# Will this change to a Trainium2 kernel pass its check?

The kernel runs 4 model parts in a row (lintf, samvit, mingru, tinystar) on the 8 cores of one Trainium2 chip. It is written with Tile and Bass and kept as a source tree under src/, which a build step joins into one file. The check builds it, runs it in the instruction-level simulator with the race detector on, and compares the outputs with a reference. The source before the change passes.

## The change

~~~diff
--- a/src/lintf/mlp.py
+++ b/src/lintf/mlp.py
@@ -27,6 +27,7 @@
     p.act.engine.preload_act_table(FN.Gelu_apprx_tanh)
     spin(p, 4, 6)
     h2 = norm(p, x1)
+    p.stream.through("s.own", after=h2[0])
     hid = up_gelu(p, t("l.hid"), t("l.h2T"), t("l.up"), t("l.cols"), C.BIAS_UP, (0, 1, 2, 3), h2, [p.stream.mark("l.up0", "l.up1", "l.up2", "l.up3")] * 4)
     steps = [(t("l.hid")[:, j, :], t("l.down")[:, j, :], hid[j], p.stream.mark(f"l.down{j // 8}")) for j in range(16)]
     m = chain(p, bank.ap, [bias_row(p, t("l.rows"), C.ROW_DOWN, ALL, 128)] + steps, bank.free, part="next")
--- a/src/mingru/mlp.py
+++ b/src/mingru/mlp.py
@@ -22,6 +22,7 @@
     xn = p.dve.after(m).scalar_tensor_tensor(t("m.xn2"), residual(p), root[:rows, :], t("m.gm"), ALU.mult, ALU.mult)
     (m,) = turn(p, t("m.xn2"), (0,), (FOUR,), xn)
     h2 = p.dve.after(m).tensor_copy(t("m.h2T"), bf16(p.bank[0])[:, 0 : 4 * rows].rearrange("p (k r) -> p k r", k=4))
+    p.stream.through("t.wv", after=h2)
     hid = []
     for c, (gb, ub) in enumerate(RING):
         for b, w in ((gb, t("m.gate")), (ub, t("m.up"))):
--- a/src/samvit/attend.py
+++ b/src/samvit/attend.py
@@ -47,6 +47,7 @@
     v = chain(p, vb.ap[:, 0:384], rows_by(t("s.hT"), t("s.wv"), slice(0, 384)) + [bias_row(p, t("s.rows"), C.ROW_V, slice(0, 384), 128)])
     v = p.dve.after(v).tensor_copy(t("s.v"), vb.ap[:, 0:384].rearrange("p (h f) -> p h f", h=6))
     vb.free = v
+    p.stream.through("t.kn", after=q)
     return [q, k], v
 def stage(p, side):
     return project(p, norm(p, side))
--- a/src/samvit/mlp.py
+++ b/src/samvit/mlp.py
@@ -44,6 +44,7 @@
     x1 = projected(p, heads)
     spin(p, 4, 6)
     h2, xh = norm(p, x1)
+    p.stream.through("m.wo", after=h2[0])
     hid = up_gelu(p, t("s.hid"), t("s.h2T"), t("s.up"), t("s.cols"), C.BIAS_UP, (0, 1, 6, 7), h2, [p.stream.mark("s.up0", "s.up1", "s.up2")] * 3)
     for c, out in enumerate(halves(p, PARTIAL)):
         steps = [bias_row(p, t("s.half"), C.ROW_DOWN, C.COLS[c], 128)]
--- a/src/schedule.py
+++ b/src/schedule.py
@@ -45,18 +45,18 @@
             nc.gpsimd.remote_dma_hostgen_rebase()
             k, mine = l_attend.stage(p)
             states = exchange.gather(p, "states", t("l.states"), t("l.mine").rearrange("p j f -> p (j f)"), mine)
-            p.stream.through("s.own", after=states.here)
+            p.stream.through("l.down1", after=states.here)
             y = l_mlp.stage(p, l_mix.stage(p, k, states))
             warm.spin(p, 0, 10)
             rows = exchange.swap(p, "rows", t("l.pair")[:, 0, :], t("l.pair")[:, 1, :], y)
-            p.stream.through("t.kn", after=rows.here)
+            p.stream.through("s.up2", after=rows.here)
         with p.section("samvit"):
             s_attend.prepare(p)
             qk, v = s_attend.stage(p, side)
             m_windows.prepare(p)
             mT = s_scores.stage(p, qk, v)
             heads = exchange.swap(p, "heads", t("s.other"), t("s.mT").rearrange("p j r -> p (j r)"), mT)
-            p.stream.through("m.wo", after=heads.here)
+            p.stream.through("s.down1", after=heads.here)
             s_mlp.early(p, mT)
             part = s_mlp.stage(p, heads)
             halves = exchange.scatter(p, "halves", t("s.halves"), t("s.part"), part, "R (m S j) c -> S (R m j) c", m=4, j=4)
@@ -67,29 +67,31 @@
             piece, y1 = m_windows.stage(p, None)
             pieces = exchange.gather(p, "pieces", t("m.pieces"), t("m.piece").rearrange("p k r -> p (k r)"), piece)
             p.stream.through("m.up", after=pieces.here)
-            exchange.to_first(p, "outs", [(p.gathered["y0"], t("l.pair")[:, 1, :]), (p.gathered["y1"], t("m.y1"))], y1)
             warm.spin(p, 1, 9)
             g = m_scan.stage(p, pieces)
             trail = exchange.scatter(p, "trail", t("m.gT"), t("m.g"), g)
-            p.stream.through("t.down", after=trail.here)
+            p.stream.through("m.down", after=trail.here)
             m_mlp.early(p)
             warm.spin(p, 1, 6)
             m_mlp.stage(p, trail)
+            exchange.to_first(p, "outs", [(p.gathered["y0"], t("l.pair")[:, 1, :]), (p.gathered["y1"], t("m.y1"))], y1)
         with p.section("tinystar"):
             t_query.prepare(p)
+            p.stream.through("t.vn")
             q, kv = t_query.stage(p)
+            exchange.gather(p, "y2", p.gathered["y2"], t("m.y2"), None)
             mT = t_attend.stage(p, q, *kv)
             h2 = t_mlp.project(p, mT)
             h2s = exchange.gather(p, "h2s", t("t.h2s"), t("t.h2T").rearrange("p k r -> p (k r)"), h2)
+            warm.spin(p, 6, 8)
             p.stream.hold(h2s.here)
         with tc.If(core == 0):
             outputs.by_rank(p, p.outs[0], p.gathered["y0"])
             outputs.by_fours(p, p.outs[1], p.gathered["y1"], 0, 16, 0)
+            outputs.by_fours(p, p.outs[2], p.gathered["y2"], 7, 3, 0)
+            outputs.by_fours(p, p.outs[2], p.gathered["y2"], 0, 7, 3)
         with p.section("tinystar_mlp"):
             shares = exchange.scatter(p, "shares", t("t.shares"), t("t.part"), t_mlp.stage(p, h2s), "R p (S c) -> S p R c")
-            exchange.gather(p, "y2", p.gathered["y2"], t("m.y2"), None)
             exchange.gather(p, "all", t("t.all"), t("t.y"), t_total.stage(p, shares))
-        outputs.by_fours(p, p.outs[2], p.gathered["y2"], 7, 3, 0)
-        outputs.by_fours(p, p.outs[2], p.gathered["y2"], 0, 7, 3)
         nc.scalar.dma_start(out=p.outs[3], in_=t("t.all").rearrange("p s c -> p (s c)"))
 
--- a/src/tinystar/query.py
+++ b/src/tinystar/query.py
@@ -33,6 +33,7 @@
     m, src = turned(p, t("t.xn")[:, 0:512], REPEATED, 0, xn)
     hT = affine(p, t("t.hT"), src, C.TILES_A, C.GAIN_A, C.BIAS_A, [m, p.cols_t])
     p.bank[0].free = hT
+    p.stream.through("t.down", after=hT)
     q, qb = None, p.bank[1]
     for j in range(6):
         q = chain(p, qb.ap[:, j * B : j * B + B], cols_by(t("t.hT"), t("t.wq"), slice(j * 128, j * 128 + 128)), hT)
--- a/src/tinystar/total.py
+++ b/src/tinystar/total.py
@@ -1,6 +1,8 @@
-from src.common.isa import ALU, X
+from src.common.mm import chain
+from src.tinystar import config as C
 def stage(p, shares):
-    t = p.t
-    m = p.dve.after(shares.there).tensor_reduce(t("t.sum"), t("t.shares").rearrange("p r c -> p c r"), X, ALU.add)
-    return p.dve.after(m).tensor_copy(t("t.y"), t("t.sum"))
+    t, n, bank = p.t, C.TOTAL, p.bank[0]
+    out = bank.ap[:n, 0:n]
+    m = chain(p, out, [(t("ident")[:n, :n], t("t.shares")[:, r, :]) for r in range(8)], [shares.there, bank.free])
+    return p.dve.after(m).tensor_copy(t("t.y"), out)
 
~~~

## Review

The change moves several p.stream.through calls, exchange.gather and to_first calls and rewrites src/tinystar/total.py. src/schedule.py: in what order do the streams and exchanges stand before the change?

~~~text
$ cat -n src/schedule.py | sed -n '1,80p'
1	from contextlib import ExitStack
2	from src.common import consts, exchange, outputs, slots, warm
3	from src.common.program import Program
4	from src.lintf import attend as l_attend
5	from src.lintf import loads as l_loads
6	from src.lintf import mix as l_mix
7	from src.lintf import mlp as l_mlp
8	from src.lintf import plan as l_plan
9	from src.mingru import loads as m_loads
10	from src.mingru import mlp as m_mlp
11	from src.mingru import plan as m_plan
12	from src.mingru import scan as m_scan
13	from src.mingru import windows as m_windows
14	from src.samvit import attend as s_attend
15	from src.samvit import loads as s_loads
16	from src.samvit import mlp as s_mlp
17	from src.samvit import plan as s_plan
18	from src.samvit import scores as s_scores
19	from src.tinystar import attend as t_attend
20	from src.tinystar import keys as t_keys
21	from src.tinystar import loads as t_loads
22	from src.tinystar import mlp as t_mlp
23	from src.tinystar import plan as t_plan
24	from src.tinystar import query as t_query
25	from src.tinystar import total as t_total
26	PLAN = [*consts.PLAN, *slots.PLAN, *l_plan.PLAN, *s_plan.PLAN, *m_plan.PLAN, *t_plan.PLAN]
27	def fill(p, core):
28	    first, second = s_loads.batches(p, core)
29	    m_own, m_late = m_loads.batches(p)
30	    vec, kn, vn, t_first, t_late = t_loads.batches(p, core)
31	    for batches in (first, [kn], second, m_own, m_late, [vec], t_first, [vn], t_late):
32	        p.stream.add(batches)
33	def run(tc, ins, outs):
34	    with ExitStack() as stack, tc.manual_schedule():
35	        p = Program(tc, ins, outs, PLAN, stack)
36	        t, nc = p.t, p.nc
37	        p.stream.add(l_loads.batches(p))
38	        side = nc.vector.snap(nc.vector.partition_id() // 4)
39	        p.gathered = slots.gathered(p)
40	        with p.section("lintf"):
41	            p.stream.through("l.up0")
42	            core = nc.sync.partition_id()
43	            fill(p, core)
44	            consts.make(p)
45	            nc.gpsimd.remote_dma_hostgen_rebase()
46	            k, mine = l_attend.stage(p)
47	            states = exchange.gather(p, "states", t("l.states"), t("l.mine").rearrange("p j f -> p (j f)"), mine)
48	            p.stream.through("s.own", after=states.here)
49	            y = l_mlp.stage(p, l_mix.stage(p, k, states))
50	            warm.spin(p, 0, 10)
51	            rows = exchange.swap(p, "rows", t("l.pair")[:, 0, :], t("l.pair")[:, 1, :], y)
52	            p.stream.through("t.kn", after=rows.here)
53	        with p.section("samvit"):
54	            s_attend.prepare(p)
55	            qk, v = s_attend.stage(p, side)
56	            m_windows.prepare(p)
57	            mT = s_scores.stage(p, qk, v)
58	            heads = exchange.swap(p, "heads", t("s.other"), t("s.mT").rearrange("p j r -> p (j r)"), mT)
59	            p.stream.through("m.wo", after=heads.here)
60	            s_mlp.early(p, mT)
61	            part = s_mlp.stage(p, heads)
62	            halves = exchange.scatter(p, "halves", t("s.halves"), t("s.part"), part, "R (m S j) c -> S (R m j) c", m=4, j=4)
63	            p.stream.through("m.gate", after=halves.here)
64	        with p.section("mingru"):
65	            m_scan.prepare(p)
66	            t_keys.turn(p, range(0, 12), (4, 5, 6, 7), t_keys.double(p))
67	            piece, y1 = m_windows.stage(p, None)
68	            pieces = exchange.gather(p, "pieces", t("m.pieces"), t("m.piece").rearrange("p k r -> p (k r)"), piece)
69	            p.stream.through("m.up", after=pieces.here)
70	            exchange.to_first(p, "outs", [(p.gathered["y0"], t("l.pair")[:, 1, :]), (p.gathered["y1"], t("m.y1"))], y1)
71	            warm.spin(p, 1, 9)
72	            g = m_scan.stage(p, pieces)
73	            trail = exchange.scatter(p, "trail", t("m.gT"), t("m.g"), g)
74	            p.stream.through("t.down", after=trail.here)
75	            m_mlp.early(p)
76	            warm.spin(p, 1, 6)
77	            m_mlp.stage(p, trail)
78	        with p.section("tinystar"):
79	            t_query.prepare(p)
80	            q, kv = t_query.stage(p)
~~~

Lines 41 to 77 show the streams up to trail at 74 and to_first at line 70 before m_scan.stage. All files of src: which files hold the stream, the exchange, the plan and the slots?

~~~text
$ wc -l src/*
    1 src/NAME
  206 src/build.py
   51 src/common/arena.py
   18 src/common/consts.py
    9 src/common/elu.py
   59 src/common/exchange.py
   17 src/common/gelu.py
    8 src/common/isa.py
   38 src/common/lanes.py
   16 src/common/mm.py
   23 src/common/norm.py
    7 src/common/outputs.py
   50 src/common/program.py
   16 src/common/slots.py
   48 src/common/stream.py
   20 src/common/turn.py
   34 src/common/vectors.py
    8 src/common/warm.py
   50 src/lintf/attend.py
    9 src/lintf/config.py
   19 src/lintf/loads.py
   51 src/lintf/mix.py
   33 src/lintf/mlp.py
   36 src/lintf/plan.py
   16 src/main.py
    7 src/mingru/config.py
   15 src/mingru/loads.py
   37 src/mingru/mlp.py
   47 src/mingru/plan.py
   27 src/mingru/scan.py
   29 src/mingru/windows.py
   52 src/samvit/attend.py
   13 src/samvit/config.py
   25 src/samvit/loads.py
   53 src/samvit/mlp.py
   43 src/samvit/plan.py
   48 src/samvit/scores.py
   94 src/schedule.py
   73 src/tinystar/attend.py
   12 src/tinystar/config.py
   15 src/tinystar/keys.py
   42 src/tinystar/loads.py
   31 src/tinystar/mlp.py
   55 src/tinystar/plan.py
   61 src/tinystar/query.py
   11 src/tinystar/residual.py
    5 src/tinystar/total.py
 1638 total
~~~

src/common/stream.py: how does through queue loads, what does its after argument order, and what does hold do?

~~~text
$ cat -n src/common/stream.py | sed -n '1,48p'
1	from src.common.lanes import Mark
2	RING = 24
3	class Batch:
4	    def __init__(self, name, loads, queue="sync"):
5	        self.name, self.loads, self.queue = name, loads, queue
6	class Stream:
7	    def __init__(self, program):
8	        self.nc = program.nc
9	        self.ring = [program.tc.alloc_semaphore(f"load{i}") for i in range(RING)]
10	        self.order, self.issued = [], 0
11	        self.begin()
12	    def begin(self):
13	        self.count, self.live, self.done = [0] * RING, {}, []
14	    def add(self, batches):
15	        self.order += batches
16	    def through(self, name, after=None):
17	        self.hold(after)
18	        while True:
19	            batch = self.order.pop(0)
20	            self.issue(batch)
21	            if batch.name == name:
22	                return
23	    def hold(self, mark):
24	        if mark is not None:
25	            self.nc.sync.wait_ge(mark.sem, mark.count)
26	    def issue(self, batch):
27	        slot = self.issued % RING
28	        self.issued += 1
29	        engine = getattr(self.nc, batch.queue)
30	        if self.count[slot]:
31	            engine.wait_ge(self.ring[slot], self.count[slot])
32	        for dst, src in batch.loads:
33	            engine.dma_start(out=dst, in_=src).then_inc(self.ring[slot], 16)
34	        self.count[slot] += 16 * len(batch.loads)
35	        mark = self.live[batch.name] = Mark(self.ring[slot], self.count[slot])
36	        self.done += [(mark, dst) for dst, _ in batch.loads]
37	        return mark
38	    def move(self, dst, src, ready):
39	        self.nc.scalar.wait_ge(ready.sem, ready.count)
40	        mark = self.issue(Batch("move", [(dst, src)], "scalar"))
41	        self.done.append((mark, src))
42	        return mark
43	    def mark(self, *names):
44	        return [self.live.get(n) for n in names]
45	    def finish(self, done):
46	        for mark, ap in self.done:
47	            t = ap.tensor
48	            done.setdefault((mark.sem, mark.count), []).append(t[tuple(slice(None) for _ in t.shape)])
~~~

src/common/stream.py shows that through holds nc.sync on the after mark, then issues batches in order up to the name; mark at line 44 returns None for a batch not yet issued. src/common/program.py: when is stream.begin run, and how do sections behave?

~~~text
$ cat -n src/common/program.py | sed -n '1,50p'
1	from contextlib import contextmanager
2	from src.common.arena import Arena
3	from src.common.lanes import EPOCH, Lane
4	from src.common.stream import Stream
5	class Bank:
6	    def __init__(self, ap):
7	        self.ap, self.free = ap, None
8	class Program:
9	    def __init__(self, tc, ins, outs, plan, stack):
10	        self.tc, self.nc = tc, tc.nc
11	        nc = tc.nc
12	        self.ins = {k: v[tuple(slice(None) for _ in v.shape)] for k, v in ins.items()}
13	        self.outs = [v[:, :] for v in outs]
14	        engines = dict(pe=nc.tensor, act=nc.scalar, dve=nc.vector, pool=nc.gpsimd)
15	        self.lanes = {k: Lane(k, e, tc.alloc_semaphore("lane_" + k)) for k, e in engines.items()}
16	        self.pe, self.act, self.dve, self.pool = (self.lanes[k] for k in engines)
17	        self.arena = Arena(tc, plan, stack)
18	        self.pairs = self.arena.pairs
19	        self.bank = [Bank(self.pairs[i // 2][:, i % 2, :]) for i in range(8)]
20	        self.stream = Stream(self)
21	        self.entered = False
22	    def t(self, name):
23	        return self.arena.ap(name)
24	    @contextmanager
25	    def section(self, name):
26	        done = {}
27	        EPOCH[0] += 1
28	        with self.tc.tile_critical(name=name, done=done):
29	            for lane in self.lanes.values():
30	                lane.begin()
31	            for bank in self.bank:
32	                bank.free = None
33	            self.stream.begin()
34	            self.finished, self.foreign = {}, []
35	            yield
36	            self.stream.finish(done)
37	            for sem, count, ap in self.foreign:
38	                done.setdefault((sem, count), []).append(whole(ap))
39	            for lane in self.lanes.values():
40	                assert lane.covered, f"{name}: the last instructions of {lane.name} raise nothing"
41	                if lane.count:
42	                    late = [whole(a) for n, a in lane.touched.items() if n not in self.finished]
43	                    done.setdefault((lane.sem, lane.count), []).extend(late)
44	            for tensor, mark in self.finished.values():
45	                done.setdefault((mark.sem, mark.count), []).append(tensor)
46	    def finish(self, ap, mark):
47	        self.finished[ap.tensor.name] = (whole(ap), mark)
48	def whole(ap):
49	    t = ap.tensor
50	    return t[tuple(slice(None) for _ in t.shape)]
~~~

The change moves gather and to_first calls; hazards are remote destinations still in use on receivers and load targets still read. src/common/slots.py: where do the gathered slots and shares lie?

~~~text
$ cat -n src/common/slots.py | sed -n '1,16p'
1	from src.common.arena import pack
2	from src.common.isa import BF16
3	PLAN = pack("recv", 0, ("l_attend", "t_sum"), [
4	    ("l.states", (128, 8, 260), BF16),
5	    ("l.pair", (128, 2, 512), BF16),
6	    ("s.other", (128, 384), BF16),
7	    ("s.halves", (128, 768), BF16),
8	    ("m.pieces", (128, 8, 192), BF16),
9	    ("m.gT", (128, 8, 40), BF16),
10	    ("t.h2s", (128, 8, 72), BF16),
11	    ("t.shares", (96, 8, 96), BF16),
12	    ("t.all", (96, 8, 96), BF16),
13	])
14	OUTPUTS = {"y0": (128, 8, 512), "y1": (64, 8, 768), "y2": (40, 8, 512)}
15	def gathered(p):
16	    return {n: p.nc.dram_tensor("gathered_" + n, list(s), BF16)[:, :, :] for n, s in OUTPUTS.items()}
~~~

The recv tiles, l.pair included, share no bytes with each other. The mingru tiles m.y1, m.y2 and the weights matter for the moved exchanges and loads. src/mingru/plan.py: which bytes do they take, and for which stages?

~~~text
$ cat -n src/mingru/plan.py | sed -n '1,47p'
1	from src.common.arena import pack
2	from src.common.isa import BF16, F32
3	FIRST, A, G, M, T = "l_attend", "m_scan", "m_gates", "m_mlp", "t_attend"
4	PLAN = [
5	    *pack("const", 8608, (FIRST, M), [
6	        ("m.vec", (2, 128), BF16),
7	        ("m.cols", (128, 3), F32),
8	        ("m.rows", (1, 512), BF16),
9	        ("m.ga", (64, 512), BF16),
10	        ("m.gm", (40, 512), BF16),
11	        ("m.fold", (128, 64), BF16),
12	        ("m.order", (64, 40), BF16),
13	    ]),
14	    *pack("w3", 0, (FIRST, M), [
15	        ("m.wy", (128, 4, 128), BF16),
16	        ("m.wu", (128, 4, 128), BF16),
17	        ("m.wf", (128, 4, 128), BF16),
18	        ("m.wo", (128, 8, 512), BF16),
19	    ]),
20	    *pack("w1", 0, ("s_attend", M), [
21	        ("m.gate", (128, 4, 1536), BF16),
22	        ("m.up", (128, 4, 1536), BF16),
23	        ("m.down", (128, 12, 512), BF16),
24	    ]),
25	    *pack("act", 0, (A, T), [("m.y1", (64, 768), BF16)]),
26	    *pack("act", 2048, (A, M), [
27	        ("m.total", (64, 2), F32),
28	        ("m.junk", (64, 512), BF16),
29	        ("m.xn", (64, 512), BF16),
30	        ("m.piece", (128, 4, 48), BF16),
31	    ]),
32	    *pack("act", 5120, (A, M), [
33	        ("m.th", (128, 320), F32),
34	        ("m.keep", (128, 320), F32),
35	        ("m.feed", (128, 320), F32),
36	        ("m.trail", (128, 320), F32),
37	        ("m.side", (128, 320), F32),
38	        ("m.g", (128, 8, 40), BF16),
39	    ]),
40	    *pack("act", 12288, (A, T), [
41	        ("m.xn2", (40, 512), BF16),
42	        ("m.h2T", (128, 4, 40), BF16),
43	        ("m.sg", (128, 12, 40), F32),
44	        ("m.hid", (128, 12, 40), BF16),
45	        ("m.y2", (40, 512), BF16),
46	    ]),
47	]
~~~

The tinystar loads t.kn, t.vn, t.wv and t.down are moved by the change. src/tinystar/plan.py: which bytes do these tiles take, and for which stages?

~~~text
$ cat -n src/tinystar/plan.py | sed -n '1,55p'
1	from src.common.arena import pack
2	from src.common.isa import BF16, F32
3	FIRST, A, M, S = "l_attend", "t_attend", "t_mlp", "t_sum"
4	PLAN = [
5	    *pack("const", 12192, (FIRST, S), [
6	        ("t.wide", (4, 768), BF16),
7	        ("t.tall", (9, 128), BF16),
8	        ("t.cols", (128, 58), F32),
9	        ("t.rows", (4, 768), BF16),
10	        ("t.eighth", (2, 768), BF16),
11	        ("t.pick", (12, 96), F32),
12	        ("t.sel", (12, 96), BF16),
13	        ("t.swap", (128, 128), BF16),
14	    ]),
15	    *pack("w4", 0, (FIRST, A), [
16	        ("t.kn", (128, 12, 6, 64), BF16),
17	        ("t.vn", (128, 12, 6, 64), BF16),
18	        ("t.kT", (128, 12, 3, 128), BF16),
19	    ]),
20	    *pack("w1", 36864, ("s_attend", A), [
21	        ("t.wq", (128, 6, 768), BF16),
22	        ("t.wk", (128, 6, 2, 64), BF16),
23	        ("t.wv", (128, 6, 64), BF16),
24	    ]),
25	    *pack("w2", 20480, ("m_scan", S), [
26	        ("t.wo", (128, 6, 768), BF16),
27	        ("t.up", (128, 6, 384), BF16),
28	        ("t.down", (128, 3, 768), BF16),
29	    ]),
30	    *pack("act", 2048, (A, S), [
31	        ("t.xn", (12, 768), BF16),
32	        ("t.hT", (128, 6, 12), BF16),
33	        ("t.hf", (128, 6, 12), F32),
34	        ("t.qT", (128, 6, 12), BF16),
35	        ("t.qq", (128, 12, 32), BF16),
36	        ("t.vnew", (12, 64), BF16),
37	        ("t.top", (128, 3), F32),
38	        ("t.tot", (128, 3, 2), F32),
39	        ("t.inv", (128, 3), F32),
40	        ("t.mix", (128, 3, 64), BF16),
41	        ("t.mT", (128, 6, 12), BF16),
42	        ("t.h2T", (128, 6, 12), BF16),
43	        ("t.x1", (12, 768), BF16),
44	        ("t.hid", (128, 3, 96), BF16),
45	    ]),
46	    *pack("w2", 0, (A, S), [
47	        ("t.pr", (128, 3, 2, 384), BF16),
48	        ("t.prT", (128, 3, 6, 128), BF16),
49	    ]),
50	    *pack("w2", 9216, (M, S), [
51	        ("t.part", (96, 768), BF16),
52	        ("t.y", (96, 96), BF16),
53	        ("t.sum", (96, 96), F32),
54	    ]),
55	]
~~~

The order of the batch names decides what each through call issues. src/tinystar/loads.py: in which order and on which queue do t.kn, t.vn, t.wv and t.down stand?

~~~text
$ cat -n src/tinystar/loads.py | sed -n '1,42p'
1	import numpy as np
2	from concourse import bass
3	from src.common.stream import Batch
4	from src.common.vectors import tall_loads, tiled, wide_loads
5	from src.tinystar import config as C
6	def cache(p, core, name, tile):
7	    src = p.ins[f"tinystar_{name}_past"].rearrange("(m s j) o n e -> m s j (o n) e", m=3, s=8)
8	    loads = []
9	    for m in range(3):
10	        mine = src[m, bass.ds(core, 1), :, :, :].rearrange("s j n e -> (s j) n e")
11	        rows = slice(4 * m, 4 * m + 4)
12	        for part, first, deep in ((tile[0:64, rows, :, :], 0, 6), (tile[64:128, rows, 0:5, :], 384, 5)):
13	            keys = mine[:, first : first + 64 * deep, :].rearrange("j (p t) e -> p j t e", t=deep)
14	            loads.append((part, keys))
15	    return loads
16	def selection():
17	    out = np.zeros((8, 12, 96), np.float32)
18	    for r in range(8):
19	        for i in range(12):
20	            out[r, i, 32 * (i // 4) + 4 * r + i % 4] = 1
21	    return out
22	def batches(p, core):
23	    i, t = (lambda n: p.ins["tinystar_" + n]), p.t
24	    split = lambda tile, src: list(zip((tile[:, 0:4], tile[:, 4:6]), tiled(i(src), joined=True)))
25	    plain = lambda name, src: Batch("t." + name, [(t("t." + name), i(src).rearrange("(k p) n -> p k n", p=128))])
26	    row = lambda n: i(n).rearrange("(a n) -> a n", a=1)
27	    table = p.nc.inline_tensor(selection(), name="row_selection")
28	    own = [
29	        Batch("t.vec", wide_loads([i(n) for n in C.WIDE], t("t.wide")) + tall_loads([i(n) for n in C.TALL], t("t.tall")) + [
30	            (t("t.rows")[0:1, :], row("b_o")),
31	            (t("t.rows")[1:2, :], row("b_down")),
32	            (t("t.rows")[2:3, 0:64], row("b_k")),
33	            (t("t.rows")[2:3, 64:128], row("b_k")),
34	            (t("t.rows")[3:4, 0:64], row("b_v")),
35	            (t("t.pick"), table[bass.ds(core, 1), :, :].rearrange("a i n -> (a i) n")),
36	        ]),
37	        Batch("t.kn", cache(p, core, "k", t("t.kn"))),
38	        Batch("t.vn", cache(p, core, "v", t("t.vn"))),
39	    ]
40	    wk = [pair for a in range(2) for pair in split(t("t.wk")[:, :, a, :], "w_k")]
41	    first = [Batch("t.wq", split(t("t.wq"), "w_q")), Batch("t.wk", wk), Batch("t.wv", split(t("t.wv"), "w_v"))]
42	    return *own, first, [plain("wo", "w_o"), Batch("t.up", [(t("t.up"), tiled(i("w_up")))]), plain("down", "w_down")]
~~~

The batch order is t.wq to t.wv before t.vn. The change loads t.vn in the tinystar section. src/tinystar/query.py: which waits cover t.vn?

~~~text
$ cat -n src/tinystar/query.py | sed -n '1,61p'
1	from src.common.isa import ALU, FN
2	from src.common.mm import bias_col, bias_row, chain, cols_by, rows_by
3	from src.common.norm import centred, statistics
4	from src.common.turn import bf16
5	from src.common.vectors import JOINED, REPEATED, SIX, columns
6	from src.tinystar import config as C
7	B = C.SEQS
8	def prepare(p):
9	    t, pool = p.t, p.pool
10	    parts = [(t("t.wide"), JOINED), (t("t.wide"), SIX), (t("t.tall"), [slice(0, 128)])]
11	    p.cols_t = columns(p, t("t.cols"), parts, 7, None, p.act)
12	    pool.tensor_copy(t("t.swap")[:, 0:64], t("ident")[:, 64:128])
13	    pool.tensor_copy(t("t.swap")[:, 64:128], t("ident")[:, 0:64])
14	    pool.tensor_copy(t("t.sel"), t("t.pick"))
15	    p.act.engine.preload_act_table(FN.Exp)
16	    p.zeros = [pool.memset(t("t.qq"), 0.0), pool.memset(t("t.pr")[:, :, 1, 320:384], 0.0)]
17	def affine(p, out, src, tiles, gain, bias, mark):
18	    four = p.t("t.cols")[:, tiles : tiles + 24].rearrange("p (k v) -> p k v", v=4)
19	    column = lambda v: four[:, :, v : v + 1].to_broadcast([128, 6, B])
20	    m = p.dve.after(mark).tensor_tensor(p.t("t.hf"), src, column(gain), ALU.mult)
21	    return p.dve.after(m).tensor_tensor(out, p.t("t.hf"), column(bias), ALU.add)
22	def turned(p, xn, tiles, bank, mark):
23	    dst = bf16(p.bank[bank])[:, 0 : 6 * B]
24	    for n, s in enumerate(tiles):
25	        lane = p.pe.after(mark, p.bank[bank].free)
26	        m = (lane if n == 5 else lane.quiet).transpose(dst[:, n * B : n * B + B], xn[:, s], p.t("ident")[:B, :B])
27	    return m, dst.rearrange("p (k r) -> p k r", k=6)
28	def stage(p):
29	    t, cols = p.t, p.t("t.cols")
30	    x = t("m.y2")[:B, :]
31	    root = statistics(p, x, C.CHUNKS, t("stat"), t("mean"), t("root")[:, 0:1], C.EPS, None)
32	    xn = centred(p, t("t.xn")[:, 0:512], x, t("mean"), t("root")[:, 0:1], root)
33	    m, src = turned(p, t("t.xn")[:, 0:512], REPEATED, 0, xn)
34	    hT = affine(p, t("t.hT"), src, C.TILES_A, C.GAIN_A, C.BIAS_A, [m, p.cols_t])
35	    p.bank[0].free = hT
36	    q, qb = None, p.bank[1]
37	    for j in range(6):
38	        q = chain(p, qb.ap[:, j * B : j * B + B], cols_by(t("t.hT"), t("t.wq"), slice(j * 128, j * 128 + 128)), hT)
39	    out = qb.ap[:, 0 : 6 * B].rearrange("p (k r) -> p k r", k=6)
40	    bias = cols[:, C.BIAS_Q : C.BIAS_Q + 6].rearrange("p (k a) -> p k a", a=1).to_broadcast([128, 6, B])
41	    q = p.dve.after(q).tensor_tensor(t("t.hf"), out, bias, ALU.add)
42	    q = p.dve.after(q).tensor_scalar(t("t.qT"), t("t.hf"), C.SCALE, None, ALU.mult)
43	    s = chain(p, p.bank[0].ap[:, 0 : 6 * B], [(t("t.swap"), t("t.qT").rearrange("p k r -> p (k r)"))], [q, p.bank[0].free])
44	    swapped = p.bank[0].ap[:, 0 : 6 * B].rearrange("p (k r) -> p k r", k=6)
45	    marks = []
46	    for lo, even, odd in ((0, t("t.qT"), swapped), (64, swapped, t("t.qT"))):
47	        for first, src in ((0, even), (6, odd)):
48	            dst, part = t("t.qq")[lo : lo + 64, :, first : first + 6], src[lo : lo + 64, :, :].rearrange("p k r -> p r k")
49	            marks.append(p.act.after(s, p.zeros).copy(dst, part) if src is swapped else p.dve.after(s, p.zeros).tensor_copy(dst, part))
50	    p.bank[0].free = marks
51	    return marks, new_entries(p, hT)
52	def new_entries(p, hT):
53	    t, rows = p.t, p.t("t.rows")
54	    kb, vb = p.bank[2], p.bank[3]
55	    wk = t("t.wk").rearrange("p k a e -> p k (a e)")
56	    k = chain(p, kb.ap[:, 0:B], cols_by(t("t.hT"), wk, slice(0, 128)) + [bias_col(p, rows, C.ROW_K, slice(0, 128), B)], hT)
57	    v = chain(p, vb.ap[:B, 0:64], rows_by(t("t.hT"), t("t.wv"), slice(0, 64)) + [bias_row(p, rows, C.ROW_V, slice(0, 64), B)])
58	    k = p.act.after(k).copy(t("t.kT")[64:128, :, 2, 64], kb.ap[64:128, 0:B])
59	    v = p.act.after(v).copy(t("t.vnew"), vb.ap[:B, 0:64])
60	    kb.free = vb.free = v
61	    return k, p.stream.move(t("t.vn")[64:65, :, 5, :], t("t.vnew"), v)
~~~

The move at query.py line 61 writes t.vn, loaded in the same section by the change. The readers of t.vn must wait for the load that the change puts into the tinystar section. src/tinystar/attend.py: which marks do the readers of t.vn take, and which banks are used?

~~~text
$ cat -n src/tinystar/attend.py | sed -n '1,73p'
1	from src.common.isa import ALU, FN, X, XY
2	from src.common.turn import bf16
3	from src.common.warm import spin
4	from src.tinystar import config as C
5	from src.tinystar.residual import early
6	SIZES = (384, 321)
7	MIX = 2
8	def scores(p, g, q, k):
9	    t, pair = p.t, p.pairs[1 + g]
10	    for s in range(C.PER_GROUP):
11	        b, out = C.PER_GROUP * g + s, slice(C.PAD * s, C.PAD * s + C.PAD)
12	        for half in range(2):
13	            lo = 64 * half
14	            lane = p.pe.after(q, k, p.bank[2 + 2 * g].free, p.bank[3 + 2 * g].free)
15	            last = s == 3 and half == 1
16	            m = (lane if last else lane.quiet).matmul(pair[out, half, 0:384], t("t.qq")[lo : lo + 64, b, :], t("t.kT")[lo : lo + 64, b, :, :].rearrange("p i n -> p (i n)"), start=True, stop=True)
17	    return m
18	def highest(p, g, m):
19	    return p.dve.after(m).tensor_reduce(p.t("t.top")[:, g : g + 1], p.pairs[1 + g][:, :, 0:384], XY, ALU.max, negate=True)
20	def raised(p, g, top):
21	    t, pair = p.t, p.pairs[1 + g]
22	    for half, n in enumerate(SIZES):
23	        m = p.act.after(top, p.zeros).activation(t("t.pr")[:, g, half, 0:n], pair[:, half, 0:n], FN.Exp, bias=t("t.top")[:, g : g + 1], accum_out=t("t.tot")[:, g, half : half + 1])
24	    p.bank[2 + 2 * g].free = p.bank[3 + 2 * g].free = m
25	    return m
26	def weights(p, g, m):
27	    t, bank = p.t, p.bank[g % 2]
28	    dst = bf16(bank)[:, 0:768].rearrange("p (j r) -> p j r", j=6)
29	    for j in range(6):
30	        lane = p.pe.after(m, bank.free)
31	        a = (j // 2) * 128
32	        k = (lane if j == 5 else lane.quiet).transpose(dst[:, j, :], t("t.pr")[:, g, j % 2, a : a + 128], t("ident"))
33	    bank.free = p.dve.after(k).tensor_copy(t("t.prT")[:, g, :, :], dst)
34	    return bank.free
35	def values(p, g, m, v):
36	    t, out = p.t, p.bank[MIX].ap[:, 64 * g : 64 * g + 64]
37	    for j in range(6):
38	        n = 128 if j < 5 else 65
39	        for s in range(C.PER_GROUP):
40	            b, rows = C.PER_GROUP * g + s, slice(C.PAD * s, C.PAD * s + C.PAD)
41	            lane = p.pe.after(m, v if j == 5 else None, p.bank[MIX].free)
42	            last = j == 5 and s == 3
43	            r = (lane if last else lane.quiet).matmul(out[rows, :], t("t.prT")[:n, g, j, rows], t("t.vn")[:n, b, j, :], start=j == 0, stop=j == 5)
44	    return r
45	def collected(p, m, inv):
46	    t, bank = p.t, p.bank[0]
47	    src = p.bank[MIX].ap[:, 0:192].rearrange("p (g e) -> p g e", g=3)
48	    d = p.dve.after(m, inv).tensor_tensor(t("t.mix"), src, t("t.inv").rearrange("p (g a) -> p g a", a=1).to_broadcast([128, 3, 64]), ALU.mult)
49	    p.bank[MIX].free = d
50	    dst = bf16(bank)[0:64, 0:384]
51	    for g in range(C.GROUPS):
52	        lane = p.pe.after(d, bank.free)
53	        k = (lane if g == 2 else lane.quiet).transpose(dst[:, 128 * g : 128 * g + 128], t("t.mix")[:, g, :], t("ident"))
54	    by_seq = dst.rearrange("p (b r) -> p b r", r=C.PAD)
55	    for par in range(2):
56	        d = p.dve.after(k).tensor_copy(t("t.mT")[64 * par : 64 * par + 64, :, :].rearrange("p j b -> p b j"), by_seq[:, :, 6 * par : 6 * par + 6])
57	    bank.free = d
58	    return d
59	def stage(p, q, k, v):
60	    groups = range(C.GROUPS)
61	    raw = [scores(p, g, q, k) for g in groups]
62	    spin(p, 0, 4)
63	    tops = [highest(p, g, raw[g]) for g in groups]
64	    marks = [raised(p, g, tops[g]) for g in groups]
65	    by_keys = [weights(p, 0, marks[0])]
66	    for g in groups:
67	        if g < 2:
68	            by_keys.append(weights(p, g + 1, marks[g + 1]))
69	        else:
70	            early(p)
71	        m = values(p, g, by_keys[g], v)
72	    d = p.dve.after(marks[-1]).tensor_reduce(p.t("t.inv"), p.t("t.tot"), X, ALU.add)
73	    return collected(p, m, p.dve.after(d).reciprocal(p.t("t.inv"), p.t("t.inv")))
~~~

A grep of src for t.vn and t.kn: which lines write or read these tiles?

~~~text
$ grep -rnE 't\.vn|t\.kn|t\.wv|vnew|\.live|stream\.mark' src
src/tinystar/query.py:57:    v = chain(p, vb.ap[:B, 0:64], rows_by(t("t.hT"), t("t.wv"), slice(0, 64)) + [bias_row(p, rows, C.ROW_V, slice(0, 64), B)])
src/tinystar/query.py:59:    v = p.act.after(v).copy(t("t.vnew"), vb.ap[:B, 0:64])
src/tinystar/query.py:61:    return k, p.stream.move(t("t.vn")[64:65, :, 5, :], t("t.vnew"), v)
src/tinystar/mlp.py:12:        x1 = chain(p, out, rows_by(t("t.mT"), t("t.wo"), C.COLS[c]), [mT, p.stream.mark("t.wo")], part="next")
src/tinystar/mlp.py:25:    hid = up_gelu(p, t("t.hid"), x, t("t.up"), t("t.cols"), C.BIAS_UP, (0, 1, 2), h2s.there, [p.stream.mark("t.up")] * 3, per_bank=1)
src/tinystar/mlp.py:28:        steps = [(t("t.sel"), t("t.x1")[:, C.COLS[c]]), bias_row(p, t("t.eighth"), C.ROW_DOWN, C.COLS[c], C.TOTAL)] + [(t("t.hid")[:, j, :], t("t.down")[:, j, C.COLS[c]], hid[j], p.stream.mark("t.down")) for j in range(3)]
src/tinystar/plan.py:16:        ("t.kn", (128, 12, 6, 64), BF16),
src/tinystar/plan.py:17:        ("t.vn", (128, 12, 6, 64), BF16),
src/tinystar/plan.py:23:        ("t.wv", (128, 6, 64), BF16),
src/tinystar/plan.py:36:        ("t.vnew", (12, 64), BF16),
src/tinystar/loads.py:37:        Batch("t.kn", cache(p, core, "k", t("t.kn"))),
src/tinystar/loads.py:38:        Batch("t.vn", cache(p, core, "v", t("t.vn"))),
src/tinystar/loads.py:41:    first = [Batch("t.wq", split(t("t.wq"), "w_q")), Batch("t.wk", wk), Batch("t.wv", split(t("t.wv"), "w_v"))]
src/tinystar/attend.py:43:            r = (lane if last else lane.quiet).matmul(out[rows, :], t("t.prT")[:n, g, j, rows], t("t.vn")[:n, b, j, :], start=j == 0, stop=j == 5)
src/tinystar/keys.py:9:            src = t("t.kn")[:, b, 2 * i : 2 * i + 2, :].rearrange("p j e -> p (j e)")
src/tinystar/keys.py:15:    return p.dve.tensor_copy(t("t.kn")[64:128, :, 5, :], t("t.kn")[0:64, :, 5, :])
src/samvit/mlp.py:23:        x1 = chain(p, out, [(other[:, k, :], t("s.far")[:, k, C.COLS[c]]) for k in range(3)], [heads.there, p.stream.mark("s.far")], part="next")
src/samvit/mlp.py:47:    hid = up_gelu(p, t("s.hid"), t("s.h2T"), t("s.up"), t("s.cols"), C.BIAS_UP, (0, 1, 6, 7), h2, [p.stream.mark("s.up0", "s.up1", "s.up2")] * 3)
src/samvit/mlp.py:50:        steps += [(t("s.hid")[:, j, :], t("s.down")[:, j, C.COLS[c]], hid[j], p.stream.mark(f"s.down{j // 6}")) for j in range(12)]
src/schedule.py:52:            p.stream.through("t.kn", after=rows.here)
src/common/stream.py:13:        self.count, self.live, self.done = [0] * RING, {}, []
src/common/stream.py:35:        mark = self.live[batch.name] = Mark(self.ring[slot], self.count[slot])
src/common/stream.py:44:        return [self.live.get(n) for n in names]
src/mingru/mlp.py:18:    x1 = chain(p, residual(p), rows_by(t("m.gT"), t("m.wo"), ALL), [trail.there, p.stream.mark("m.wo")], part="next")
src/mingru/mlp.py:30:                m = chain(p, p.bank[b].ap[:, n * rows : n * rows + rows], [(w[:, k, j * 128 : j * 128 + 128], t("m.h2T")[:, k, :]) for k in range(4)], [h2, p.stream.mark("m.gate", "m.up"), p.bank[b].free])
src/mingru/mlp.py:35:    steps = [(t("m.hid")[:, j, :], t("m.down")[:, j, :], hid[j // 4], p.stream.mark("m.down")) for j in range(12)]
src/mingru/scan.py:15:    mf, mu, my = chain(p, f, over(t("m.wf")), [pieces.there, p.stream.mark("m.wf", "m.wu", "m.wy"), [p.bank[b].free for b in (4, 5, 6)]]), chain(p, u, over(t("m.wu"))), chain(p, y, over(t("m.wy")))
src/lintf/mix.py:15:        m = chain(p, bank.ap[:, s], steps, p.stream.mark("l.wq"))
src/lintf/mix.py:51:    return chain(p, p.bank[RESIDUAL].ap, rows_by(p.t("l.mT"), p.t("l.wo"), ALL), [mT, p.stream.mark("l.wo")], part="next")
src/lintf/mlp.py:30:    hid = up_gelu(p, t("l.hid"), t("l.h2T"), t("l.up"), t("l.cols"), C.BIAS_UP, (0, 1, 2, 3), h2, [p.stream.mark("l.up0", "l.up1", "l.up2", "l.up3")] * 4)
src/lintf/mlp.py:31:    steps = [(t("l.hid")[:, j, :], t("l.down")[:, j, :], hid[j], p.stream.mark(f"l.down{j // 8}")) for j in range(16)]
src/lintf/attend.py:11:    root = statistics(p, t("l.x"), [ALL], t("stat"), t("mean"), t("root")[:, 0:1], C.EPS, p.stream.mark("l.x"))
src/lintf/attend.py:13:    ready = columns(p, cols, [(t("l.wide"), FOUR), (t("l.tall"), [ALL_128])], 7, p.stream.mark("l.vec"), p.act)
src/lintf/attend.py:28:    biases = [p.ident_ready, p.stream.mark("l.rows")]
src/lintf/attend.py:31:    k = chain(p, kb.ap, rows_by(t("l.hT"), t("l.wk"), ALL) + [bias_row(p, rows, C.ROW_K, ALL, 128)], [hT, biases, p.stream.mark("l.wk")])
src/lintf/attend.py:32:    v = chain(p, vb.ap, rows_by(t("l.hT"), t("l.wv"), ALL) + [bias_row(p, rows, C.ROW_V, ALL, 128)], [p.stream.mark("l.wv")])
~~~

The grep shows t.vn read at attend.py line 43 with the move mark v only at j equal to 5 (line 41), and no stream.mark("t.vn") in src. src/common/lanes.py: what do after, quiet and covered do?

~~~text
$ cat -n src/common/lanes.py | sed -n '1,38p'
1	EPOCH = [0]
2	class Mark:
3	    def __init__(self, sem, count):
4	        self.sem, self.count, self.epoch = sem, count, EPOCH[0]
5	class Quiet:
6	    def __init__(self, lane):
7	        self.lane = lane
8	    def __getattr__(self, op):
9	        return lambda *args, **how: self.lane.issue(op, False, args, how)
10	class Lane:
11	    def __init__(self, name, engine, sem):
12	        self.name, self.engine, self.sem = name, engine, sem
13	        self.quiet = Quiet(self)
14	        self.begin()
15	    def begin(self):
16	        self.count, self.covered, self.seen, self.touched = 0, True, {}, {}
17	    def after(self, *marks):
18	        for m in marks:
19	            if isinstance(m, (list, tuple)):
20	                self.after(*m)
21	            elif m is not None and m.epoch == EPOCH[0] and self.seen.get(id(m.sem), 0) < m.count:
22	                self.engine.wait_ge(m.sem, m.count)
23	                self.seen[id(m.sem)] = m.count
24	        return self
25	    def issue(self, op, marked, args, how):
26	        for a in (*args, *how.values()):
27	            tensor = getattr(a, "tensor", None)
28	            if tensor is not None and tensor.name not in self.touched:
29	                self.touched[tensor.name] = a
30	        inst = getattr(self.engine, op)(*args, **how)
31	        self.covered = marked
32	        if not marked:
33	            return None
34	        inst.then_inc(self.sem, 1)
35	        self.count += 1
36	        return Mark(self.sem, self.count)
37	    def __getattr__(self, op):
38	        return lambda *args, **how: self.issue(op, True, args, how)
~~~

t.vn is the open hazard: attend.py line 43 reads a load that the same section now issues. What does the check report for the changed kernel?

## Verdict

1. The change delays loads, moves to_first and the y2 gather, and sums shares on PE.
2. Before, through("t.down") at schedule.py line 74 issued t.vn in the mingru section; stream.finish (program.py line 36) passed its marks to done, likely awaited on entry to tinystar.
3. Now through("t.vn") issues it on sync inside tinystar, after t_query.prepare. Its reader is the PE matmul at attend.py line 43. Line 41 waits for the by_keys mark m, the bank and, at j 5, for v, the mark of the move on the scalar queue (query.py line 61). No stream.mark("t.vn") exists in the grep over src, and the sync hold on hT waits for DVE, not for the load. PE reads t.vn unordered with the DMA: this should fire.
4. Order of names: t.wv, t.vn, t.down matches fill; hT is a lane mark whose loads are issued earlier: no deadlock seen.
5. The mark of t.wo is taken after issue. t.kn and t.wv have their readers one section later.
6. Late to_first: l.pair shares no bytes in slots.py, and m.y1 (act 0 to 1536) lies below t.xn at 2048.
7. Open: tile_critical's entry wait was not read.

Forecast: data race.

## The check

~~~text
tile_stack_lintf_samvit_mingru_tinystar.py: 45 modules, 1487 lines
E   concourse.bass_interp.WorkerRaceCondition: Worker process crashed during simulation: 1 (exit code 1), 2 (exit code 1), 3 (exit code 1), 4 (exit code 1), 5 (exit code 1), 6 (exit code 1), 7 (exit code 1), 8 (exit code 1)
E   Worker 1 raised bass_rust.RaceCondition: Single-core race (core 0)
E   READ(timed_kernel/t.vn_155) without proper synchronization with prior op WRITE(timed_kernel/t.vn_155) that updates load15 to 32, but this READ only waited on load15 >= 16. The prior op is SDMA packets on HWDGE queue of SP (qSPDynamicHW) engines 0,1,2,3,4,5,6,7,8,9,10,11,12,13,14,15 (#73 on engine 0).
E   Prior Instruction I-2895 :  SP DMACopy wait:S[load15]>=16 out=[dt.bfloat16@timed_kernel/t.vn_155_set:[[4608, 64], [384, 4], [1, 384]], R64[SP_bcreg0_lo:SP_bcreg0_hi]] in=[dt.bfloat16@tinystar_v_past_set:R[SP_tmp_3760][[384, 64], [45056, 4], [1, 384]], R64[SP_bcreg0_lo:SP_bcreg0_hi]] queue=qSPDynamicHW mode=Copy oob_is_err=True cce_op=AluOpType.bypass single_packet=False ant_dge_precooked=False  update:S[load15]+=16 layer=timed_kernel
E   Current Instruction I-3075 :  PE Matmult wait:S[lane_dve]>=96 out=[dt.float32@pair1_set:[[1024, 32], [1, 64]]] in=[dt.bfloat16@timed_kernel/t.vn_155_set:[[4608, 128], [1, 64]], dt.bfloat16@timed_kernel/t.prT_3063_set:[[2304, 128], [1, 32]]] start_tensor_calc=True stop_tensor_calc=False tile_size=(128, 32) tile_position=(0, 0)  layer=timed_kernel
E   Prior WRITE AP: PhysicalAccessPattern(ap=[[4608, 64], [384, 4], [1, 384]], offset=0, dtype=dt.bfloat16, dynamic_ap_info=None, memref='timed_kernel/t.vn_155', memsetref='timed_kernel/t.vn_155_set', shape_register=None, bass_ap=None)
E   Current READ AP: PhysicalAccessPattern(ap=[[4608, 128], [1, 64]], offset=0, dtype=dt.bfloat16, dynamic_ap_info=None, memref='timed_kernel/t.vn_155', memsetref='timed_kernel/t.vn_155_set', shape_register=None, bass_ap=None)
E   Shadow view of prior WRITE:1186
E   Shadow view of current READ:1301
E   Prior Instruction Traceback:
E     File "test_sim_stack_lintf_samvit_mingru_tinystar.py", line 1161, in test_tile_stack_lintf_samvit_mingru_tinystar
E       _rtest()
E     File "test_sim_stack_lintf_samvit_mingru_tinystar.py", line 867, in test_tile_stack_lintf_samvit_mingru_tinystar
E       _ret = tile_stack_lintf_samvit_mingru_tinystar_kernel(tc, ins, outs)
E     File "src/main.py:16, in tile_stack_lintf_samvit_mingru_tinystar_kernel
E       schedule__run(tc, ins, outs)
E     File "src/schedule.py:80, in schedule__run
E       p.stream.through("t.vn")
E     File "src/common/stream.py:20, in through
E       self.issue(batch)
E     File "src/common/stream.py:33, in issue
E       engine.dma_start(out=dst, in_=src).then_inc(self.ring[slot], 16)
E   Current Instruction Traceback:
E     File "test_sim_stack_lintf_samvit_mingru_tinystar.py", line 1161, in test_tile_stack_lintf_samvit_mingru_tinystar
E       _rtest()
E     File "test_sim_stack_lintf_samvit_mingru_tinystar.py", line 867, in test_tile_stack_lintf_samvit_mingru_tinystar
E       _ret = tile_stack_lintf_samvit_mingru_tinystar_kernel(tc, ins, outs)
E     File "src/main.py:16, in tile_stack_lintf_samvit_mingru_tinystar_kernel
E       schedule__run(tc, ins, outs)
E     File "src/schedule.py:83, in schedule__run
E       mT = tinystar_attend__stage(p, q, *kv)
E     File "src/tinystar/attend.py:71, in tinystar_attend__stage
E       m = tinystar_attend__values(p, g, by_keys[g], v)
E     File "src/tinystar/attend.py:43, in tinystar_attend__values
E       r = (lane if last else lane.quiet).matmul(out[rows, :], t("t.prT")[:n, g, j, rows], t("t.vn")[:n, b, j, :], start=j == 0, stop=j == 5)
E     File "src/common/lanes.py:9, in <lambda>
E       return lambda *args, **how: self.lane.issue(op, False, args, how)
E     File "src/common/lanes.py:30, in issue
E       inst = getattr(self.engine, op)(*args, **how)
E   caused by RuntimeError: in instruction I-3075: OpDebugInfo(OpDebugInfoData { op_name: None, tensorizer_id: None, filename: Some("tile_stack_lintf_samvit_mingru_tinystar.py"), lineno: Some(94), bass_funcname: Some("common_lanes__Lane.issue"), kernel_name: Some("test_tile_stack_lintf_samvit_mingru_tinystar:timed_kernel"), 
E   (The other workers' errors are in this exception's `raised`, and on stderr.)
1 failed
~~~

## Finding the cause

The check answered with a RaceCondition on t.vn, between the DMA write from src/schedule.py line 80 and the PE matmul at src/tinystar/attend.py line 43. This run asks: does a wait for the t.vn mark in values clear the race, and does any other fault remain?

The detector names I-2895, an SP DMA write of t.vn that raises load15 to 32, and I-3075, a PE Matmult read of t.vn that waits for lane_dve at 96. The write comes from the added p.stream.through("t.vn") at src/schedule.py line 80, inside the tinystar section; the read is src/tinystar/attend.py line 43. There, line 41 waits for m, for bank MIX and, at j 5, for v, which is the mark of the later move on the scalar queue. The load itself has a mark in stream.live, but values takes no mark of t.vn. Before the change the load stood in the mingru section, whose done list carried it. Moving it into the section of its reader removed that cover without adding a wait in values.

~~~diff
--- a/src/tinystar/attend.py
+++ b/src/tinystar/attend.py
@@ -38,7 +38,7 @@
         n = 128 if j < 5 else 65
         for s in range(C.PER_GROUP):
             b, rows = C.PER_GROUP * g + s, slice(C.PAD * s, C.PAD * s + C.PAD)
-            lane = p.pe.after(m, v if j == 5 else None, p.bank[MIX].free)
+            lane = p.pe.after(m, p.stream.mark("t.vn"), v if j == 5 else None, p.bank[MIX].free)
             last = j == 5 and s == 3
             r = (lane if last else lane.quiet).matmul(out[rows, :], t("t.prT")[:n, g, j, rows], t("t.vn")[:n, b, j, :], start=j == 0, stop=j == 5)
     return r
~~~

The PE wait for the whole t.vn batch, 6 loads of 16, orders the matmuls after the load, so the race on t.vn should go away. The kernel will likely pass, since the other moved loads have marks or readers in a later section.

~~~text
tile_stack_lintf_samvit_mingru_tinystar.py: 45 modules, 1487 lines
Relative error of output 0 in the simulator: 2.730e-03
Relative error of output 1 in the simulator: 4.127e-03
Relative error of output 2 in the simulator: 5.113e-03
Relative error of output 3 in the simulator: 6.109e-03
1 passed
~~~

## Why

The added p.stream.through("t.vn") at src/schedule.py line 80 issues the t.vn load on the SP queue inside the tinystar section, where the PE matmul at src/tinystar/attend.py line 43 reads the tile. Line 41 waited for m, for bank MIX and, at j 5, for v, the mark of the separate move on the scalar queue; it took no mark of the load. The check raised RaceCondition: the write updates load15 to 32, the read had waited only for 16. With p.stream.mark("t.vn") added to line 41 and the load left in place, the kernel passed.

Here the t.vn load held when issued in mingru, a section before its reader, without p.stream.mark("t.vn") in values; issued in tinystar, it failed without that mark and held with it.

Read before the verdict: src/schedule.py:1-80, src/common/stream.py:1-48, src/common/program.py:1-50, src/common/slots.py:1-16, src/mingru/plan.py:1-47, src/tinystar/plan.py:1-55, src/tinystar/loads.py:1-42, src/tinystar/query.py:1-61, src/tinystar/attend.py:1-73, src/common/lanes.py:1-38.
